# Will this change to a Trainium2 kernel pass its check?

The kernel runs 3 model parts in a row (mamba780, stable3, mt5d) on the 8 cores of one Trainium2 chip. It is written with Tile and Bass and kept as a source tree under src/, which a build step joins into one file. The check builds it, runs it in the instruction-level simulator with the race detector on, and compares the outputs with a reference. The source before the change passes.

## The change

~~~diff
--- a/src/mamba780/decay.py
+++ b/src/mamba780/decay.py
@@ -3,13 +3,6 @@
 from src.common.tables import TANH, switch
 from src.common.types import BF, F4, FN, OP, P
 from src.mamba780.config import OWN_HEADS, T
-def softplus(k, w, out, x):
-    nc, shape = k.nc, list(x.shape)
-    e = w.tile("sp_e", shape, F4)
-    nc.scalar.activation(e[:], x, FN.Abs)
-    nc.scalar.activation(e[:], e[:], FN.Exp, scale=-1.0)
-    nc.scalar.activation(e[:], e[:], FN.Ln, bias=1.0)
-    nc.vector.scalar_tensor_tensor(out, x, 0.0, e[:], OP.max, OP.add)
 def triangles(k, m):
     nc, w = k.nc, m.work
     m.tri = w.tile("tri", [P, T], BF)
@@ -21,19 +14,22 @@
     select(nc, m.anti[:], OP.is_ge, 0.0, -1, 1)
     nc.gpsimd.memset(m.mask[:], 0.0)
     select(nc, m.mask[:], OP.is_ge, MASKED, -1, 1)
-def steps(k, m):
+def steps_begin(k, m):
     nc, w = k.nc, m.work
     shape = [T, OWN_HEADS]
-    rate = w.tile("rate", shape, F4)
-    nc.scalar.activation(rate[:], m.a_log[:], FN.Exp)
-    pre = w.tile("dt_pre", shape, F4)
-    nc.vector.tensor_tensor(pre[:], m.dt_ps[:], m.dt_bias[:], OP.add)
-    dt = w.tile("dt", shape, F4)
-    softplus(k, w, dt[:], pre[:])
+    m.rate, m.pre, m.log = (w.tile(n, shape, F4) for n in ("rate", "dt_pre", "dt_log"))
+    nc.vector.tensor_tensor(m.pre[:], m.dt_ps[:], m.dt_bias[:], OP.add)
+    nc.scalar.activation(m.log[:], m.pre[:], FN.Abs)
+    nc.scalar.activation(m.log[:], m.log[:], FN.Exp, scale=-1.0)
+    nc.scalar.activation(m.log[:], m.log[:], FN.Ln, bias=1.0)
     switch(k, TANH)
-    m.dt_half = w.tile("dt_half", shape, F4)
-    adt = w.tile("adt", shape, F4)
-    nc.vector.scalar_tensor_tensor(adt[:], dt[:], -1.0, rate[:], OP.mult, OP.mult)
+    nc.scalar.activation(m.rate[:], m.a_log[:], FN.Exp)
+def steps_end(k, m):
+    nc, w = k.nc, m.work
+    shape = [T, OWN_HEADS]
+    dt, adt, m.dt_half = (w.tile(n, shape, F4) for n in ("dt", "adt", "dt_half"))
+    nc.vector.scalar_tensor_tensor(dt[:], m.pre[:], 0.0, m.log[:], OP.max, OP.add)
+    nc.vector.scalar_tensor_tensor(adt[:], dt[:], -1.0, m.rate[:], OP.mult, OP.mult)
     m.adt = w.tile("adt_parts", [T, 2, OWN_HEADS], BF)
     nc.vector.tensor_copy(m.adt[:, 0, :], adt[:])
     nc.vector.tensor_tensor(m.adt[:, 1, :], adt[:], m.adt[:, 0, :], OP.subtract)
--- a/src/mt5d/attend.py
+++ b/src/mt5d/attend.py
@@ -10,20 +10,19 @@
     out = w.tile(name + "_x", [P, NK, B], F4)
     low = w.tile(name + "_xb", [P, NK, B], BF)
     sq = w.tile(name + "_sq", [P, NK, B], BF)
-    first, banks = None, []
+    banks = []
     for g in range(2):
         ps = k.bank(3 + g, f"{name}_back{g}", [P, 3, B], F4)
         for i in range(3):
             c = 3 * g + i
-            last = chain(nc, ps[:, i, :], ((w_o[:, r, c * P : (c + 1) * P], every[:, r, :]) for r in range(NK)))
-            first = first if c else last
+            chain(nc, ps[:, i, :], ((w_o[:, r, c * P : (c + 1) * P], every[:, r, :]) for r in range(NK)))
         part = slice(3 * g, 3 * g + 3)
         nc.vector.tensor_tensor(low[:, part, :], ps[:], x[:, part, :], OP.add)
         nc.scalar.activation(sq[:, part, :], low[:, part, :], FN.Square)
         banks.append((part, ps))
     for part, ps in banks:
         nc.vector.tensor_tensor(out[:, part, :], ps[:], x[:, part, :], OP.add)
-    return out, low, sq, first
+    return out, low, sq
 def mask(k, d):
     k.nc.gpsimd.memset(d.mask[:], 0.0)
     select(k.nc, d.mask[:], OP.is_ge, MASKED, 1, -1)
@@ -45,7 +44,7 @@
     nc.vector.tensor_tensor(xg[:], x, d.gain[:, 0:NK].unsqueeze(2).to_broadcast([P, NK, B]), OP.mult)
     nc.scalar.activation(sq[:], x, FN.Square)
     qps, kps, vps = k.bank(1, "a_q_ps", [P, B], F4), k.bank(2, "a_k_ps", [P, B], F4), k.bank(3, "a_v_ps", [B, P], F4)
-    first = chain(nc, qps[:], ((d.w_q[:, j, :], xg[:, j, :]) for j in range(NK)))
+    chain(nc, qps[:], ((d.w_q[:, j, :], xg[:, j, :]) for j in range(NK)))
     chain(nc, kps[:], ((d.w_k[:, j, :], xg[:, j, :]) for j in range(NK)))
     rstd = stats(k, d, "a", sq)
     chain(nc, vps[:], ((xg[:, j, :], d.w_v[:, j, :]) for j in range(NK)))
@@ -67,7 +66,6 @@
         flip(k, pps[:, h, :], soft.prob[:, h, :])
     nc.scalar.copy(pT[:], pps[:])
     weigh_values(k, d, soft, [[pT[:, h, :]] for h in range(OWN_HEADS)], [v[:]], msg, "a")
-    return first
 def cross_attend(k, d, xb, sq, msg):
     nc, w = k.nc, d.work
     qps = k.bank(5, "c_q_ps", [P, B], F4)
--- a/src/mt5d/load.py
+++ b/src/mt5d/load.py
@@ -6,12 +6,11 @@
     d.gains = k.fixed.tile("d_gains", [3 * NK, P], BF)
     for i, name in enumerate(("g_a", "g_c", "g_m")):
         k.nc.gpsimd.dma_start(out=d.gains[i * NK : (i + 1) * NK, :], in_=k.ins["mt5d_" + name].rearrange("(j p) -> j p", p=P))
-def load_weights(k, d, parts):
-    heads = bass.ds(d.mine * P, P)
-    def rows(tile, name, cols=slice(None)):
+def load_weights(k, d, names):
+    for name in names:
+        tile = d.tiles[name]
+        cols = bass.ds(d.mine * P, P) if tile.shape[2] == P else slice(None)
         k.stream.load(tile[:], k.ins["mt5d_" + name].rearrange("(j p) n -> p j n", p=P)[:, :, cols])
-    for tile, name in parts:
-        rows(tile, name, heads if tile.shape[2] == P else slice(None))
 def gain_columns(k, d):
     ps = k.bank(5, "d_gain_ps", [P, 3 * NK], BF)
     flip(k, ps[:], d.gains[:])
--- a/src/mt5d/plan.py
+++ b/src/mt5d/plan.py
@@ -11,6 +11,7 @@
     d.w_o, d.w_co = (f.tile("d_w_" + n, [P, NK, D], BF) for n in ("o", "co"))
     d.w_gate, d.w_up = (f.tile("d_w_" + n, [P, NK, OWN_HID], BF) for n in ("gate", "up"))
     d.w_down = f.tile("d_w_down", [P, HID // P, P], BF)
+    d.tiles = {n: getattr(d, n) for n in ("mem", "w_ck", "w_cv", "w_q", "w_k", "w_v", "w_cq", "w_o", "w_co", "w_gate", "w_up", "w_down")}
     d.kT = f.tile("d_kT", [P, MEM], BF)
     d.v = f.tile("d_v", [P, NM, P], BF)
     d.memT = k.arena.frame("proj", skip=9984).tile("d_memT", [P, NK, MEM], BF)
--- a/src/schedule.py
+++ b/src/schedule.py
@@ -57,37 +57,37 @@
     s_load.load_vals(k, s, 0)
     for c in range(4, 8):
         keys.turn_chunk(k, s, c)
-    warm(k, 8)
+    warm(k, 24)
     d = stable(k, s, x, y0)
     decoder(k, s, d, x)
     x.finish()
 def mamba(k, m, x):
-    warm(k, 9)
+    warm(k, 8)
     norm.norm(k, m)
     project.project_dt(k, m)
     small.columns(k, m)
+    decay.steps_begin(k, m)
+    k.nc.vector.memset(m.uT[:, :, 0 : mc.TAPS - 1], 0.0)
+    small.diagonals(k, m, (3, 4, 0, 1, 2))
+    decay.steps_end(k, m)
     project.project_u(k, m, (3, 4), 1, k.nc.scalar.copy)
-    k.nc.vector.memset(m.uT[:, :, 0 : mc.TAPS - 1], 0.0)
-    decay.steps(k, m)
-    small.diagonals(k, m, (3, 4))
     decay.fade(k, m)
     conv.conv(k, m, (3, 4), 3)
-    small.diagonals(k, m, (0, 1, 2))
     small.diagonal_skip(k, m)
     project.project_u(k, m, (0, 1, 2), 2, k.nc.vector.tensor_copy)
     mix.link(k, m)
     project.project_z(k, m, (0,))
     conv.conv(k, m, (0, 1, 2), 4)
     project.project_z(k, m, (1, 2))
+    mix.values(k, m)
+    warm(k, 6)
     conv.gate(k, m)
-    mix.values(k, m)
     switch(k, LOGS)
     mix.mix(k, m, x.mine["mix"])
     x.trade("mix")
 def stable(k, s, x, y0):
     vec, act = k.nc.vector.tensor_copy, k.nc.scalar.copy
     s_norm.norm(k, s, y0)
-    s_norm.rows(k, s, y0)
     s_project.project(k, s, 0)
     s_project.keep(k, s, 0, vec)
     s_project.rotate(k, s, 0)
@@ -97,57 +97,56 @@
     scores.queries(k, s)
     s_project.rotate(k, s, 1)
     s_project.new_scores(k, s)
+    s_norm.rows(k, s, y0)
     s_plan.plan_late(k, s)
     for i in range(sc.PAIRS):
         scores.scores(k, s, i)
+        if i == scores.PER:
+            s_project.project(k, s, 2)
+            s_project.keep(k, s, 2, act)
     s_plan.plan_vals(k, s, 3)
     s_load.load_vals(k, s, 5)
     d = d_plan.plan(k)
     s_load.load_out(k, s, "a")
-    parts = ((d.mem, "mem"), (d.w_ck, "w_ck"), (d.w_cv, "w_cv"), (d.w_q, "w_q"), (d.w_k, "w_k"), (d.w_v, "w_v"), (d.w_o, "w_o"), (d.w_cq, "w_cq"))
-    d_load.load_weights(k, d, parts)
+    names = ("mem", "w_ck", "w_cv", "w_q", "w_k", "w_v", "w_o", "w_cq", "w_co", "w_gate", "w_up", "w_down")
+    d_load.load_weights(k, d, names)
+    s_load.load_out(k, s, "r")
     scores.by_sequence(k, s)
-    s_project.project(k, s, 2)
     soft.weigh(k, s)
-    s_project.keep(k, s, 2, act)
     soft.spread(k, s)
     values.new_values(k, s)
     values.pads(k, s)
+    memory.turn(k, d)
     values.values(k, s, x.mine["heads"][:])
     return d
 def decoder(k, s, d, x):
-    load = lambda *parts: d_load.load_weights(k, d, parts)
     d_load.load_small(k, d)
     heads = x.gather("heads")
     d_plan.plan_work(k, d)
     attend.mask(k, d)
     d_load.gain_columns(k, d)
-    memory.turn(k, d)
+    memory.keys(k, d)
+    memory.values(k, d)
     s_out.out_a(k, s, heads, x.mine["y1a"])
     y1 = x.gather("y1a")
-    memory.keys(k, d)
-    memory.values(k, d)
+    d_load.fold(k, d, 1, (d.w_cq,))
+    d_load.fold(k, d, 2, (d.w_gate, d.w_up))
+    warm(k, 12)
     x0 = y1[:, 0 : dc.NK, :]
-    k.stream.hold(attend.self_attend(k, d, x0, x.mine["self"]))
-    load((d.w_co, "w_co"), (d.w_gate, "w_gate"), (d.w_up, "w_up"))
+    attend.self_attend(k, d, x0, x.mine["self"])
     mixed = x.gather("self")
-    d_load.fold(k, d, 1, (d.w_cq,))
-    warm(k, 10)
-    x1, x1b, sq, first = attend.project_back(k, d, "a", mixed, d.w_o, x0)
-    k.stream.hold(first)
-    load((d.w_down, "w_down"))
-    s_load.load_out(k, s, "r")
+    s_out.out_r(k, s, heads, x.mine["y1r"])
+    x1, x1b, sq = attend.project_back(k, d, "a", mixed, d.w_o, x0)
+    s_out.rows_r(k, x.gather("y1r"))
     attend.cross_attend(k, d, x1b, sq, x.mine["cross"])
     mixed = x.gather("cross")
-    d_load.fold(k, d, 2, (d.w_gate, d.w_up))
     s_out.rows_a(k, d.work, y1)
     warm(k, 6)
-    x2, x2b, sq, _ = attend.project_back(k, d, "c", mixed, d.w_co, x1)
+    x2, x2b, sq = attend.project_back(k, d, "c", mixed, d.w_co, x1)
     ffn.hidden(k, d, x2b, sq, x.mine["hidden"], lambda: switch(k, TANH))
     every = x.gather("hidden")
     ffn.residual(k, d, x2)
-    s_out.out_r(k, s, heads, x.mine["y1r"])
-    s_out.rows_r(k, x.gather("y1r"))
+    warm(k, 12)
     ffn.down(k, d, every, x.mine["y2"])
     ffn.store(k, x.gather("y2"))
 
--- a/src/stable3/norm.py
+++ b/src/stable3/norm.py
@@ -39,7 +39,7 @@
 def rows(k, s, y0):
     nc = k.nc
     rows = y0[:, :, 0 : COLS // 2].bitcast(BF)
-    nc.gpsimd.tensor_copy(s.x[:, 0:START_C].rearrange("t (r c) -> t r c", c=COLS), rows)
-    nc.gpsimd.tensor_copy(s.x[:, START_C:], s.x[:, 0 : D - START_C])
+    nc.scalar.copy(s.x[:, 0:START_C].rearrange("t (r c) -> t r c", c=COLS), rows)
+    nc.scalar.copy(s.x[:, START_C:], s.x[:, 0 : D - START_C])
     nc.gpsimd.dma_start(out=k.outs[0][:, :], in_=s.x[:, 0:START_C])
 
--- a/src/stable3/plan.py
+++ b/src/stable3/plan.py
@@ -8,6 +8,7 @@
     s = Stable()
     proj, early = k.arena.frame("proj"), k.arena.frame("vals", skip=EARLY)
     s.work = early
+    s.spent = k.arena.frame("inbox")
     s.wA = proj.tile("wA", [P, 3, NA, OWN], BF)
     s.wB = proj.tile("wB", [P, 3, NB, OWN], BF)
     s.wC = proj.tile("wC", [P, 3, NA, OWN], BF)
@@ -28,7 +29,7 @@
         s.vals.append(s.val_frame.tile(f"vals{i}", [P, VAL_CHUNK * VLO * E + pad], BF))
 def plan_late(k, s):
     late = k.arena.frame("proj")
-    s.late, s.tail = late, k.arena.frame("keys", skip=56 * 1024)
+    s.late, s.tail = late, k.arena.frame("keys", skip=55_808)
     s.s_sb = k.arena.frame("keys").tile("s_sb", [P, PAIRS, UNITS * OWN_HEADS], F4)
     s.p = late.tile("p_diag", [P, TWO * OWN_HEADS, VLO, G], BF)
     s.w_o = k.arena.frame("proj", skip=17920).tile("s_w_o", [E, HEADS, COLS_A + COLS_R], BF)
--- a/src/stable3/project.py
+++ b/src/stable3/project.py
@@ -19,7 +19,7 @@
     nc.vector.tensor_tensor(lo, part[0][:], part[1][:], OP.subtract)
     nc.vector.tensor_tensor(hi, part[2][:], part[3][:], OP.add)
 def new_scores(k, s):
-    nc, w = k.nc, s.work
+    nc, w = k.nc, s.spent
     prod = w.tile("s_prod", [B, OWN_HEADS, E], F4)
     nc.vector.tensor_tensor(prod[:], s.qkv[:, 0, :, :], s.qkv[:, 1, :, :], OP.mult)
     s.s_new = w.tile("s_new", [B, OWN_HEADS], F4)
--- a/src/stable3/scores.py
+++ b/src/stable3/scores.py
@@ -12,7 +12,7 @@
 def queries(k, s):
     nc = k.nc
     todo = windows()
-    s.q = s.work.tile("q_win", [P, len(todo), OWN_HEADS, PAIRS], BF)
+    s.q = s.spent.tile("q_win", [P, len(todo), OWN_HEADS, PAIRS], BF)
     pick = k.consts.ident[0:B, 0:B].rearrange("b (a x) -> b x a", x=2)
     for i in range(0, len(todo), 2):
         ps = k.bank((3, 4, 2)[i // 2 % 3], f"q_ps{i}", [P, 2, OWN_HEADS, PAIRS], F4)
--- a/src/stable3/soft.py
+++ b/src/stable3/soft.py
@@ -3,7 +3,7 @@
 from src.common.types import AX, BF, F4, FN, OP, P
 from src.stable3.config import B, G, TWO, OWN_HEADS, SCALE, SHI, SLO, VHI, VLO
 def weigh(k, s):
-    nc, w = k.nc, s.late
+    nc, w = k.nc, s.tail
     col = [B, OWN_HEADS]
     top, low, gap, total, fresh, inv = (w.tile("s_" + n, col, F4) for n in ("top", "low", "gap", "sum", "fresh", "inv"))
     prob = w.tile("s_prob", [B, OWN_HEADS, SLO, SHI], F4)
~~~

## Review

The change moves memory frames, stream loads and engine orders across three models. In which order does the source before the change issue its phases?

~~~text
$ cat -n src/schedule.py | sed -n '1,80p'
1	from src.common.consts import Consts
2	from src.common.exchange import Exchange
3	from src.common.pe import warm
4	from src.common.tables import LOGS, TANH, switch
5	from src.common.types import BF, CORES, ENG, F4, P
6	from src.mamba780 import config as mc
7	from src.mamba780 import conv, decay, mix, norm, out, project, small
8	from src.mamba780 import load as m_load
9	from src.mamba780.plan import plan as m_plan
10	from src.mt5d import attend, ffn, memory
11	from src.mt5d import config as dc
12	from src.mt5d import load as d_load
13	from src.mt5d import plan as d_plan
14	from src.stable3 import config as sc
15	from src.stable3 import keys, scores, soft, values
16	from src.stable3 import load as s_load
17	from src.stable3 import norm as s_norm
18	from src.stable3 import out as s_out
19	from src.stable3 import plan as s_plan
20	from src.stable3 import project as s_project
21	MESSAGES = {
22	    "mix": ((mc.T, CORES, mc.MIX), F4, True),
23	    "y0": ((mc.T, mc.MSG), F4, False),
24	    "heads": ((sc.E, sc.OWN_HEADS, sc.B), BF, False),
25	    "y1a": ((P, sc.B), BF, False),
26	    "y1r": ((sc.B, sc.COLS_R), BF, False),
27	    "self": ((P, dc.B), BF, False),
28	    "cross": ((P, dc.B), BF, False),
29	    "hidden": ((P, dc.NH * dc.B), BF, False),
30	    "y2": ((dc.B, P), BF, False),
31	}
32	def run(k, stack):
33	    k.x = x = Exchange(k, stack, MESSAGES)
34	    stack.enter_context(k.tc.manual_schedule(engines={ENG.PE, ENG.DVE, ENG.Activation, ENG.SP}))
35	    m, s = m_plan(k), s_plan.plan(k)
36	    switch(k, LOGS)
37	    m_load.load_x(k, m)
38	    m_load.load_small(k, m)
39	    m_load.load_weights(k, m)
40	    s_load.load_weights(k, s, 0)
41	    k.consts = Consts(k)
42	    decay.triangles(k, m)
43	    s_load.load_small(k, s)
44	    s_norm.weights(k, s)
45	    soft.masks(k, s)
46	    scores.prepare(k, s)
47	    mamba(k, m, x)
48	    s_plan.plan_cache(k, s)
49	    s_load.load_keys(k, s, 0, 8)
50	    s_load.load_weights(k, s, 1)
51	    s_load.load_weights(k, s, 2)
52	    for c in range(4):
53	        keys.turn_chunk(k, s, c)
54	    out.out(k, m, x.got["mix"], x.mine["y0"])
55	    y0 = x.gather("y0")
56	    s_plan.plan_vals(k, s, 5)
57	    s_load.load_vals(k, s, 0)
58	    for c in range(4, 8):
59	        keys.turn_chunk(k, s, c)
60	    warm(k, 8)
61	    d = stable(k, s, x, y0)
62	    decoder(k, s, d, x)
63	    x.finish()
64	def mamba(k, m, x):
65	    warm(k, 9)
66	    norm.norm(k, m)
67	    project.project_dt(k, m)
68	    small.columns(k, m)
69	    project.project_u(k, m, (3, 4), 1, k.nc.scalar.copy)
70	    k.nc.vector.memset(m.uT[:, :, 0 : mc.TAPS - 1], 0.0)
71	    decay.steps(k, m)
72	    small.diagonals(k, m, (3, 4))
73	    decay.fade(k, m)
74	    conv.conv(k, m, (3, 4), 3)
75	    small.diagonals(k, m, (0, 1, 2))
76	    small.diagonal_skip(k, m)
77	    project.project_u(k, m, (0, 1, 2), 2, k.nc.vector.tensor_copy)
78	    mix.link(k, m)
79	    project.project_z(k, m, (0,))
80	    conv.conv(k, m, (0, 1, 2), 4)
~~~

Which tiles does the exchange allocate?

~~~text
$ grep -rnE . src/common/exchange.py
1:from src.common.types import CORES
2:GROUP = [list(range(CORES))]
3:class Exchange:
4:    def __init__(self, k, stack, shapes):
5:        inbox, outbox = k.arena.frame("inbox"), k.fixed
6:        self.k = k
7:        self.mine = {n: outbox.tile("out_" + n, list(s), d) for n, (s, d, _) in shapes.items()}
8:        self.got = {n: inbox.tile("in_" + n, list(s) if trade else [s[0], CORES, *s[1:]], d) for n, (s, d, trade) in shapes.items()}
9:        self.cc = stack.enter_context(k.tc.collective(replica_groups=GROUP, shared_outs=[t[:] for t in self.got.values()], sems=len(shapes) + 1))
10:        *sems, self.local = self.cc.sems
11:        self.sem = dict(zip(shapes, sems))
12:        self.sent = 0
13:    def _send(self, name, **pattern):
14:        mine, got = self.mine[name], self.got[name]
15:        n = self.cc.remote_dma_broadcast_einops(got[:], mine[:], remote_sem=self.sem[name], local_sem=self.local, **pattern)
16:        self.sent += self.k.nc.gpsimd.remote_dma_broadcast_local_sem_inc
17:        self.cc.wait_inc(self.sem[name], n, acquire=[got[:]])
18:        return got
19:    def gather(self, name):
20:        free = " ".join("abcd"[: len(self.mine[name].shape) - 1])
21:        return self._send(name, repeat=f"R p {free} -> S p R {free}")
22:    def trade(self, name):
23:        free = " ".join("abcd"[: len(self.mine[name].shape) - 2])
24:        return self._send(name, rearrange=f"R p S {free} -> S p R {free}")
25:    def finish(self):
26:        self.cc.wait_inc(self.local, self.sent, acquire_for_writing=[t[:] for t in self.mine.values()], block_collective=True)
~~~

The plan of stable3 was changed at the frames inbox and keys with skip 55808. Which tiles lie in each region there, and in what sequence?

~~~text
$ cat -n src/stable3/plan.py | sed -n '1,34p'
1	from src.common.types import BF, F4, P
2	from src.mamba780.config import T
3	from src.stable3.config import B, COLS_A, COLS_R, D, E, G, HEADS, KEY_CHUNK, NA, NB, OWN, OWN_HEADS, PAD, PAIRS, SLO, TWO, UNITS, VAL_CHUNK, VLO
4	EARLY = 44_416
5	class Stable:
6	    pass
7	def plan(k):
8	    s = Stable()
9	    proj, early = k.arena.frame("proj"), k.arena.frame("vals", skip=EARLY)
10	    s.work = early
11	    s.wA = proj.tile("wA", [P, 3, NA, OWN], BF)
12	    s.wB = proj.tile("wB", [P, 3, NB, OWN], BF)
13	    s.wC = proj.tile("wC", [P, 3, NA, OWN], BF)
14	    s.x = k.fixed.tile("s_x", [T, D], BF)
15	    s.xn = early.tile("s_xn", [T, D - 1024], BF)
16	    s.hT = k.fixed.tile("s_hT", [P, NA + NB + NA, B], BF)
17	    s.qkv = k.fixed.tile("s_qkv", [B, 3, OWN_HEADS, E], F4)
18	    s.xT = early.tile("s_xT", [P, NA + NB, B], BF)
19	    s.q_pad = early.tile("q_pad", [B, OWN_HEADS, PAD + E + PAD], BF)
20	    return s
21	def plan_cache(k, s):
22	    keys, s.val_frame = k.arena.frame("keys"), k.arena.frame("vals")
23	    s.keys = [keys.tile(f"keys{i}", [P, KEY_CHUNK * SLO * E], BF) for i in range(B // KEY_CHUNK)]
24	    s.vals = []
25	def plan_vals(k, s, n):
26	    for i in range(len(s.vals), len(s.vals) + n):
27	        pad = 64 if i == G // VAL_CHUNK - 1 else 0
28	        s.vals.append(s.val_frame.tile(f"vals{i}", [P, VAL_CHUNK * VLO * E + pad], BF))
29	def plan_late(k, s):
30	    late = k.arena.frame("proj")
31	    s.late, s.tail = late, k.arena.frame("keys", skip=56 * 1024)
32	    s.s_sb = k.arena.frame("keys").tile("s_sb", [P, PAIRS, UNITS * OWN_HEADS], F4)
33	    s.p = late.tile("p_diag", [P, TWO * OWN_HEADS, VLO, G], BF)
34	    s.w_o = k.arena.frame("proj", skip=17920).tile("s_w_o", [E, HEADS, COLS_A + COLS_R], BF)
~~~

Lines 5 and 8 of exchange.py place each received message in the inbox from offset 0, in the order of MESSAGES, and plan.py now adds a frame there. What sizes do the mamba780 constants give mix and y0?

~~~text
$ grep -rnE . src/mamba780/config.py
1:T = 128
2:D = 1536
3:KT = D // 128
4:HEADS, HE = 48, 64
5:OWN_HEADS = HEADS // 8
6:OWN = OWN_HEADS * HE
7:NCH = OWN // 128
8:WIDE = 3072
9:STATE = 128
10:NU = NCH + 2
11:TAPS = 4
12:EPS = 1e-5
13:COLS = D // 8
14:CUT = 64
15:MIX = COLS // 2 + 1
16:MSG = COLS // 2 + 4
~~~

What values do B, E, OWN_HEADS, PAIRS, UNITS and the chunk constants of stable3 have?

~~~text
$ grep -rnE . src/stable3/config.py
1:B = 96
2:FIRST = 32
3:D = 2560
4:HEADS, OWN_HEADS, E = 32, 4, 80
5:OWN = OWN_HEADS * E
6:PAST = 128
7:SCALE = 0.111803399
8:EPS = 1e-6
9:TURN = 10
10:NA, NB = 8, 4
11:START_B, START_C = 1024, 1536
12:SHI, SLO = 32, 4
13:PAIRS = B // 2
14:BLOCKS = 5
15:UNITS = 2 * SLO
16:PAD = 128
17:VHI, VLO, TWO = 16, 8, 2
18:G = B // TWO
19:COLS_A, COLS_R, START_R = 128, 192, 1024
20:KEY_CHUNK, VAL_CHUNK = 12, 6
~~~

How many windows do the score queries use, which sets the size of q_win?

~~~text
$ grep -rnE . src/stable3/scores.py
1:from src.common.types import BF, F4, P
2:from src.stable3.config import B, BLOCKS, E, OWN_HEADS, PAD, PAIRS, SHI, SLO, UNITS
3:from src.stable3.keys import turned
4:BANKS = 3
5:PER = PAIRS // BANKS
6:def windows():
7:    return [(c, u, PAD + P * c - E * u) for c in range(BLOCKS) for u in range(UNITS) if E * u < P * (c + 1) and E * (u + 1) > P * c]
8:def prepare(k, s):
9:    k.nc.gpsimd.memset(s.q_pad[:], 0.0)
10:def pad_queries(k, s):
11:    k.nc.vector.tensor_copy(s.q_pad[:, :, PAD : PAD + E], s.qkv[:, 0, :, :])
12:def queries(k, s):
13:    nc = k.nc
14:    todo = windows()
15:    s.q = s.work.tile("q_win", [P, len(todo), OWN_HEADS, PAIRS], BF)
16:    pick = k.consts.ident[0:B, 0:B].rearrange("b (a x) -> b x a", x=2)
17:    for i in range(0, len(todo), 2):
18:        ps = k.bank((3, 4, 2)[i // 2 % 3], f"q_ps{i}", [P, 2, OWN_HEADS, PAIRS], F4)
19:        for j in range(2):
20:            _, u, at = todo[i + j]
21:            for h in range(OWN_HEADS):
22:                nc.tensor.matmul(ps[:, j, h, :], lhsT=s.q_pad[:, h, at : at + P], rhs=pick[:, u // SLO, :], start=True, stop=True)
23:        (nc.scalar.copy if i % 4 else nc.vector.tensor_copy)(s.q[:, i : i + 2, :, :], ps[:])
24:def scores(k, s, i):
25:    nc = k.nc
26:    g, j = divmod(i, PER)
27:    if j == 0:
28:        s.s_ps = k.bank((5, 0, 1)[g], f"s_ps{g}", [P, PER, UNITS * OWN_HEADS], F4)
29:        nc.tensor.matmul(s.s_ps[:].rearrange("p a c -> p (a c)"), lhsT=k.consts.ident[:], rhs=k.consts.zero[:], start=True, stop=False)
30:    todo, kT = windows(), turned(s, i)
31:    for c in range(BLOCKS):
32:        mine = [n for n, t in enumerate(todo) if t[0] == c]
33:        u0, n = todo[mine[0]][1], len(mine)
34:        nc.tensor.matmul(s.s_ps[:, j, u0 * OWN_HEADS : (u0 + n) * OWN_HEADS], lhsT=kT[:, c, :],
35:                         rhs=s.q[:, mine[0] : mine[0] + n, :, i], start=False, stop=j == PER - 1 and c == BLOCKS - 1)
36:    if j == PER - 1:
37:        (nc.scalar.copy if g == 1 else nc.vector.tensor_copy)(s.s_sb[:, g * PER : (g + 1) * PER, :], s.s_ps[:])
38:def by_sequence(k, s):
39:    s.t = []
40:    cols = s.s_sb[:].rearrange("p a (x l h) -> p (a x) l h", l=SLO, h=OWN_HEADS)
(45 lines in all)
~~~

Where does the mt5d plan file place the decoder's tiles?

~~~text
$ grep -rnE . src/mt5d/plan.py
1:from src.common.types import BF, F4, P
2:from src.mt5d.config import B, D, HEAD_CORES, HID, MEM, NK, NM, OWN_HID
3:class Decoder:
4:    pass
5:def plan(k):
6:    d = Decoder()
7:    d.mine = k.pid % HEAD_CORES
8:    f = k.arena.frame("keys", skip=7680)
9:    d.mem = f.tile("d_mem", [P, NM, D], BF)
10:    d.w_ck, d.w_cv, d.w_q, d.w_k, d.w_v, d.w_cq = (f.tile("d_w_" + n, [P, NK, P], BF) for n in ("ck", "cv", "q", "k", "v", "cq"))
11:    d.w_o, d.w_co = (f.tile("d_w_" + n, [P, NK, D], BF) for n in ("o", "co"))
12:    d.w_gate, d.w_up = (f.tile("d_w_" + n, [P, NK, OWN_HID], BF) for n in ("gate", "up"))
13:    d.w_down = f.tile("d_w_down", [P, HID // P, P], BF)
14:    d.kT = f.tile("d_kT", [P, MEM], BF)
15:    d.v = f.tile("d_v", [P, NM, P], BF)
16:    d.memT = k.arena.frame("proj", skip=9984).tile("d_memT", [P, NK, MEM], BF)
17:    return d
18:def plan_work(k, d):
19:    d.work = k.arena.frame("vals")
20:    d.mask = d.work.tile("a_mask", [B, B], F4)
~~~

Twelve windows make q_win 12*4*48*2 = 4608 bytes from inbox offset 0. Message mix takes 8*97*4 = 3104, so y0 lies at 3104 to 6304, while the change reads y0 in rows after queries. What do the docs say of tiles at a fixed offset and their release?

~~~text
$ grep -rnE 'releas|overlap|offset=' docs
(library or docs, not printed)
~~~

How do norm and rows of stable3 read y0, which lines, and on which engines?

~~~text
$ cat -n src/stable3/norm.py | sed -n '1,44p'
1	from src.common.norms import rsqrt_mean
2	from src.common.pe import flip
3	from src.common.types import AX, BF, CORES, F4, FN, OP, P
4	from src.mamba780.config import COLS, T
5	from src.stable3.config import D, EPS, FIRST, NA, NB, START_B, START_C
6	def weights(k, s):
7	    s.counts = k.fixed.tile("counts", [T, CORES, 2, 2], F4)
8	    k.nc.gpsimd.memset(s.counts[:], 1.0 / D)
9	    k.nc.gpsimd.memset(s.counts[:, 0:5, :, :], 2.0 / D)
10	    k.nc.gpsimd.memset(s.counts[:, 5, :, 0], 2.0 / D)
11	def norm(k, s, y0):
12	    nc, w = k.nc, s.work
13	    sums = y0[:, :, COLS // 2 :].rearrange("t r (c a) -> t r c a", a=2)
14	    part = w.tile("s_parts", [T, CORES, 2, 2], F4)
15	    first = nc.vector.tensor_tensor(part[:], sums, s.counts[:], OP.mult)
16	    mean = w.tile("s_mean", [T, 2], F4)
17	    nc.vector.tensor_reduce(mean[:], part[:].rearrange("t r c a -> t c r a"), AX.XY, OP.add)
18	    var = w.tile("s_nvar", [T, 1], F4)
19	    nc.vector.scalar_tensor_tensor(var[:], mean[:, 0:1], mean[:, 0:1], mean[:, 1:2], OP.mult, OP.subtract)
20	    nc.vector.tensor_scalar(var[:], var[:], 0.0, None, OP.min)
21	    rstd = rsqrt_mean(k, w, "s", var[:], -1.0, EPS)
22	    rows = y0[:, :, 0 : COLS // 2].bitcast(BF)
23	    nc.vector.tensor_scalar(s.xn[:].rearrange("t (r c) -> t r c", c=COLS), rows, mean[:, 0:1], rstd[:], OP.subtract, OP.mult)
24	    split = [s.xn[:, 0:START_B].rearrange("t (p s) -> t s p", s=NA)[:, j, :] for j in range(NA)]
25	    split += [s.xn[:, START_B:].rearrange("t (p s) -> t s p", s=NB)[:, j, :] for j in range(NB)]
26	    for g in range(3):
27	        ps = k.bank((0, 5, 1)[g], f"s_xT_ps{g}", [P, 4, T], BF)
28	        for i in range(4):
29	            flip(k, ps[:, i, :], split[4 * g + i])
30	        (nc.scalar.copy if g == 1 else nc.vector.tensor_copy)(s.xT[:, 4 * g : 4 * g + 4, :], ps[:, :, FIRST:])
31	    for c in range(NA + NB + NA):
32	        x = c if c < NA + NB else c - NA - NB
33	        gain, bias = s.gain[:, c : c + 1], s.bias[:, c : c + 1]
34	        if c % 3 == 2:
35	            nc.scalar.activation(s.hT[:, c, :], s.xT[:, x, :], FN.Identity, scale=gain, bias=bias)
36	        else:
37	            nc.vector.tensor_scalar(s.hT[:, c, :], s.xT[:, x, :], gain, bias, OP.mult, OP.add)
38	    return first
39	def rows(k, s, y0):
40	    nc = k.nc
41	    rows = y0[:, :, 0 : COLS // 2].bitcast(BF)
42	    nc.gpsimd.tensor_copy(s.x[:, 0:START_C].rearrange("t (r c) -> t r c", c=COLS), rows)
43	    nc.gpsimd.tensor_copy(s.x[:, START_C:], s.x[:, 0 : D - START_C])
44	    nc.gpsimd.dma_start(out=k.outs[0][:, :], in_=s.x[:, 0:START_C])
~~~

The norm lines show y0 read by rows at line 42 in bfloat16, at 3104 to 6304 of the inbox. The docs grep pointed to 02-tile.md lines 48 to 61 on offsets. What happens on an access to a tile whose bytes a later tile already wrote?

~~~text
$ cat -n docs/trainium-docs/programming-models/02-tile.md | sed -n '44,84p'
(library or docs, not printed)
~~~

Line 48 of 02-tile.md says, of tiles placed with offset=, that Tile holds back the first write of a tile until every earlier-written tile on those bytes has been used for the last time. Line 62 says that the compile stops if a single instruction has one tile as its input and a different tile on the same bytes as its output. What do the docs say of manual schedules and the order kept on an engine?

~~~text
$ grep -rnE 'manual_schedule|Deadlock detected' docs/trainium-docs/programming-models/02-tile.md
(library or docs, not printed)
~~~

Line 184 of 02-tile.md says that inside a manual_schedule region a listed engine keeps the written order. Line 206 says that the compile stops if an instruction there needs a pool slot which nothing but a later instruction of the same engine frees. What decoder constants set where d_v ends against the tail at 55808?

~~~text
$ grep -rnE . src/mt5d/config.py
1:B = 96
2:D = 768
3:NK = D // 128
4:HE, OWN_HEADS = 64, 2
5:HEAD_CORES = 6
6:MEM = 640
7:NM = MEM // 128
8:HID = 2048
9:OWN_HID = HID // 8
10:NH = OWN_HID // 128
11:SCALE = 0.125
12:EPS = 1e-6
13:GELU_A, GELU_B = 0.7978845608028654, 0.044715
~~~

The constants put d_v's end at 7680+7680+9216+18432+6144+4096+1280+1280 = 55808 of keys, where the changed tail starts, so the tail is clear of the decoder tiles. What does the check report for q_win, whose bytes 0 to 4608 cover part of y0 at 3104 to 6304 while rows still has to read y0?

## Verdict

1. The change moves q_win, s_prod and s_new to the inbox from offset 0, and calls s_norm.rows after queries and new_scores, its two copies now on the Activation engine.
2. exchange.py line 8 places mix at 0 to 3104 (8*97*4) and y0 at 3104 to 6304 (8*100*4). windows() gives 12 entries, so q_win takes 12*4*48*2 = 4608 bytes and shares 3104 to 4608 with y0. s_prod and s_new end at 4608+1280+32 = 5920, short of heads at 6304.
3. Before, q_win lay in the vals frame, and rows ran on GpSimd before the projections.
4. Tile makes q_win's first write wait for the last use of y0 (02-tile.md line 48). That use is the scalar.copy of rows. schedule.py line 34 keeps Activation in written order, and scores.py line 23 puts q_win copies on Activation ahead of rows. The slot is freed by a later instruction of the same engine, which line 206 calls a deadlock at compile.
5. Mix is read by out.out before (schedule.py line 54); that closes it. Decoder tiles end at 55808, exactly where the tail starts. memT ends at 9984+7680 = 17664, below w_o at 17920.
6. Open, weighed lower: PSUM banks around memory.turn, the earlier project 2 and out_r, the removed stream holds, and the activation table in steps_begin. The cycle in step 4 stops the build first.

Forecast: deadlock.

## The check

~~~text
tile_stack_mamba780_stable3_mt5d.py: 40 modules, 1162 lines
E   concourse.bass_interp.DeadlockException: Deadlock detected!
E   Tile v_new_1545 (needed by I-1546, InstMemset from src/stable3/values.py:5) is waiting for a slot of tag 'offset=59584 bytes=1024 bufs=1 align_bytes=32' of pool 'arena' (bufs=1); live tiles on the bytes of that tag's free slots: keys7_563.
E   Tile a_mask_1991 (needed by I-1992, InstMemset from src/mt5d/attend.py:27) is waiting for a slot of tag 'offset=61440 bytes=384 bufs=1 align_bytes=32' of pool 'arena' (bufs=1); live tiles on the bytes of that tag's free slots: vals0_768.
E   Tile q_win_1076 (needed by I-1086, InstTensorCopy from src/stable3/scores.py:23) is waiting for a slot of tag 'offset=161408 bytes=4608 bufs=1 align_bytes=32' of pool 'arena' (bufs=1); live tiles on the bytes of that tag's free slots: in_y0_117.
E   Tile q_ps6_1107 (needed by I-1108, InstMatmult from src/stable3/scores.py:22) is waiting for a slot of tag 'offset=6144 bytes=2048 bufs=1 align_bytes=32' of pool 'banks' (bufs=1); all of that tag's slots are held by q_ps0_1077.
E   If the tiles on a line above must be live at the same time, raise bufs= for their tag or give some of them another tag.
E   If tiles on the same bytes must be live at the same time, give one of them other bytes, for example with offset= or a larger ring window.
Core 0 deadlocked waiting for tile slot v_new_1545 (space=SB, bytes=131072, tag=Some("offset=59584 bytes=1024 bufs=1 align_bytes=32_arena_95")) in I-1546
Core 0 deadlocked waiting for tile slot a_mask_1991 (space=SB, bytes=49152, tag=Some("offset=61440 bytes=384 bufs=1 align_bytes=32_arena_95")) in I-1992
Core 0 deadlocked waiting for tile slot q_win_1076 (space=SB, bytes=589824, tag=Some("offset=161408 bytes=4608 bufs=1 align_bytes=32_arena_95")) in I-1086
Core 0 deadlocked waiting for tile slot q_win_1076 (space=SB, bytes=589824, tag=Some("offset=161408 bytes=4608 bufs=1 align_bytes=32_arena_95")) in I-1096
Core 0 deadlocked waiting for tile slot q_ps6_1107 (space=PSUM, bytes=262144, tag=Some("offset=6144 bytes=2048 bufs=1 align_bytes=32_banks_98")) in I-1108
(cores stuck: [0]; every core's waits and its program are in check.log)
1 failed
~~~

## Finding the cause

The output says that q_win at scores.py:23 waits for a slot whose bytes in_y0 still holds, as step 4 worked out, and v_new and a_mask wait on keys7 and vals0, likely downstream. Does calling rows before pad_queries, ahead of each q_win write, let the build order the kernel?

The message names q_win_1076, needed by the copies of scores.py:23, waiting for bytes that in_y0_117 still holds. The change builds q_win in s.spent, the inbox frame from offset 0, so q_win takes 0 to 4608, while y0 lies at 3104 to 6304 (exchange.py line 8). The slot frees after y0's last read, the first copy in rows of stable3/norm.py, which the change puts on Activation. In schedule.py, rows now follows scores.queries and new_scores. Activation keeps the written order (schedule.py line 34) and is asked for q_win copies ahead of rows, so the copy waits for rows and rows waits behind the copy. q_ps6 waits because q_ps0 is not drained. The waits of v_new on keys7 and a_mask on vals0 are likely later links of the same chain.

~~~diff
--- a/src/schedule.py
+++ b/src/schedule.py
@@ -92,12 +92,12 @@
     s_project.keep(k, s, 0, vec)
     s_project.rotate(k, s, 0)
     s_project.project(k, s, 1)
+    s_norm.rows(k, s, y0)
     scores.pad_queries(k, s)
     s_project.keep(k, s, 1, act)
     scores.queries(k, s)
     s_project.rotate(k, s, 1)
     s_project.new_scores(k, s)
-    s_norm.rows(k, s, y0)
     s_plan.plan_late(k, s)
     for i in range(sc.PAIRS):
         scores.scores(k, s, i)
~~~

The build should get past q_win, because the last read of y0 now stands ahead of its first write on Activation, and v_new and a_mask should obtain their slots. The check likely passes; a second fault in the moved decoder phases remains possible, since their banks were not read.

~~~text
tile_stack_mamba780_stable3_mt5d.py: 40 modules, 1162 lines
Relative error of output 0 in the simulator: 4.136e-03
Relative error of output 1 in the simulator: 5.112e-03
Relative error of output 2 in the simulator: 7.828e-03
1 passed
~~~

The fix was run again with one part left out at a time (lines of the changed kernel):
- src/schedule.py:95: needed; without it: E   AssertionError: Releasing unallocated Tile BassTileRelease(name='I-2566', opcode='TileRelease', engine=EngineType.SP, debug=OpDebugInfo(op_name=None, tensorizer_id=None, filename='
- src/schedule.py:100: needed; without it: E   concourse.bass_interp.DeadlockException: Deadlock detected!

## Why

The change places q_win at inbox bytes 0 to 4608, over part of y0 at 3104 to 6304, and calls s_norm.rows, whose first copy reads y0, on Activation after scores.queries. Activation keeps the written order (src/schedule.py line 34), so its q_win copies at src/stable3/scores.py line 23 waited for y0's bytes while rows stood behind them. The build reported q_win waiting for bytes held by in_y0. With the rows call moved before pad_queries the check passed; with the late call kept as well, the build deadlocked again, its tiles not printed. No run moved q_win off y0's bytes or put rows back on GpSimd, so those parts are not isolated.

The build failed with q_win on y0's bytes and a rows call behind the q_win copies; the source before the change and the version that passed both call rows ahead of scores.queries.

Read before the verdict: src/schedule.py:1-80, src/stable3/plan.py:1-34, src/stable3/norm.py:1-44, docs/trainium-docs/programming-models/02-tile.md:44-84.
